# Will this change to a Trainium2 kernel pass its check?

The kernel runs 4 model parts in a row (aimv2, gmlpb, mamba370, rnnt) on the 8 cores of one Trainium2 chip. It is written with Tile and Bass and kept as a source tree under src/, which a build step joins into one file. The check builds it, runs it in the instruction-level simulator with the race detector on, and compares the outputs with a reference. The source before the change passes.

## The change

~~~diff
--- a/src/aimv2/attention.py
+++ b/src/aimv2/attention.py
@@ -9,7 +9,7 @@
 from src.common.lanes import Steps
 from src.common.pe import warm
 from src.common.section import behind, finished, section
-from src.gmlpb.position import pad, permute
+from src.gmlpb.position import Turn, pad, permute
 WEIGHTS = {1: "k", 2: "q", 5: "v"}
 FRONT = ("SQ0", "SQ1", "RT0", "SC0", "RT1", "T0", "SC1", "T1", "D0", "SQ2", "Wk", "D1", "RT2", "SC2", "k0a", "SQ3", "T2", "Wq", "RT3", "Ek0a",
          "D2", "q0a", "SC3", "SQ5", "T3", "Eq0a", "SQ4", "D3", "RT4", "SQ6", "SC4", "k0b", "SC5", "Ek0b", "T4", "SQ7", "q0b", "SQ8", "D4",
@@ -76,9 +76,13 @@
         s.need(nc.gpsimd, "SC9")
         own = own_rows(k, own_lane, pid)
         run(BACK)
-        warm(k, k.bank[0], 12)
+        turn = Turn(k)
+        turn.tiles(k.bank[0:4], 4)
+        warm(k, k.bank[4], 12)
+        turned = [turn.copy(*at) for at in ((nc.vector, k.dve), (nc.scalar, k.act)) * 2]
         s.need(nc.gpsimd, "V9", "q2")
         permute(k, range(4))
+        finished(k, "wposT", *turned[2:])
         finished(k, "send1a", s.at["PD1"])
         finished(k, "send1b", s.at["PD2"])
         finished(k, "recv2", (k.pool, padded))
--- a/src/aimv2/dense.py
+++ b/src/aimv2/dense.py
@@ -23,7 +23,7 @@
         k.stream.issue("wpg")
         ready = [own.last_turn(k.bank[6])]
         own.root()
-        turn.tiles(k.bank[4:6])
+        turn.tiles(k.bank[4:6], 0)
         for lane, c in ready:
             lane.hold(nc.tensor, c)
         gate_up.ahead(k, 0, (k.bank[0], k.bank[1]))
@@ -47,17 +47,14 @@
         nc.scalar.preload_act_table_set(LN_EXP)
         k.act(nc.scalar.activation(k["hf"][:], k["hdt"][:, 1, :], ACT.Exp))
         copied[0].hold(nc.tensor, copied[1])
-        k.dve.hold(nc.tensor, ready)
+        k.dve.hold(nc.tensor, ready[-2])
         halves = [(k.bank[b], slice(256 * i, 256 * i + 256)) for i, b in enumerate((0, 4))]
-        counts = [first_sums(k, 0, bank, cols=cols) for bank, cols in halves]
-        turn.tiles([k.bank[b] for b in (5, 7, 3, 6)])
+        counts = [first_sums(k, 0, bank, cols=cols, late=(gate_up.GROUPS[-1][0], ready[-1])) for bank, cols in halves]
         sums = gate_up.later(k, 0, (k.bank[1], k.bank[2]))
         ready = dense_in.norm_in(k, [lambda i=i, h=h: first_out(k, 0, *h, counts[i]) for i, h in enumerate(halves)], k.bank[4])
         k.stream.issue("down11")
         nc.scalar.preload_act_table_set(GELU)
         left = gate_up.later_out(k, 0, (k.bank[1], k.bank[2]), sums)
-        for engine, lane in ((nc.scalar, k.act), (nc.scalar, k.act), (nc.vector, k.dve), (nc.vector, k.dve)):
-            copied = turn.copy(engine, lane)
         k.io[0].hold(nc.tensor, rows)
         k.io[0].hold(nc.vector, rows)
         done = dense_in.second_half(k, ready, [k.bank[b] for b in (0, 4, 1)], left)
@@ -68,11 +65,10 @@
         finished(k, "gvn", (k.dve, send))
         nc.scalar.preload_act_table_set(GELU)
         banks = [k.bank[b] for b in (3, 6, 7, 5)]
-        copied[0].hold(nc.tensor, copied[1])
         k.act.hold(nc.tensor, done[0])
         counts = dense_in.first_half(k, banks)
         k.act.hold(nc.tensor, done[2])
-        turn.tiles(k.bank[0:2])
+        turn.tiles(k.bank[0:2], 2)
         sums = gate_up.later(k, 1, (k.bank[2], k.bank[4]))
         order_positions(k)
         dense_in.gelu_first(k, counts, banks)
--- a/src/aimv2/down.py
+++ b/src/aimv2/down.py
@@ -1,9 +1,11 @@
 from src.common.dims import ABC, ALU, D
 from src.common.section import finished
 TILES = 22
-def first_sums(k, n, bank, lo=0, hi=TILES, cols=slice(0, 512)):
+def first_sums(k, n, bank, lo=0, hi=TILES, cols=slice(0, 512), late=(TILES, 0)):
     nc = k.nc
     for f in range(lo, hi):
+        if f == late[0]:
+            k.dve.hold(nc.tensor, late[1])
         k.stream.ready(nc.tensor, f"down{n}{f // 8}")
         last = nc.tensor.matmul(bank[0:ABC, cols], k["hid"][:, f, 0:ABC], k[f"down{n}{f // 8}"][:, f % 8, cols], start=f == 0, stop=f == TILES - 1)
     return k.pe(last)
--- a/src/aimv2/gate_up.py
+++ b/src/aimv2/gate_up.py
@@ -66,5 +66,5 @@
         sg_read[g] = dve(nc.vector.tensor_tensor(hid[:, f0:f0 + cnt, 0:width], sg, view[1], ALU.mult))
         banks.give((act, c), (dve, sg_read[g]))
         behind(g)
-    return dve.n
+    return [sg_read[g] for g in range(len(GROUPS))]
 
--- a/src/gmlpb/dense_out.py
+++ b/src/gmlpb/dense_out.py
@@ -11,12 +11,13 @@
         gate = k["uT"][:].rearrange("p (c q) t -> p q c t", q=2)
         k.stream.ready(nc.tensor, "wout0", "wout1")
         for q in range(2):
-            if q:
-                dve.hold(nc.sync, c)
-                k.stream.issue("rin1")
-            c = dve(nc.vector.tensor_tensor(prod[:, 8 * q:8 * q + 8], k[f"recv3_{q}"][:], gate[:, q], ALU.mult))
-            dve.hold(nc.tensor, c)
             for core in range(8):
+                if core % 4 == 0:
+                    half = slice(core, core + 4)
+                    dve.hold(nc.tensor, dve(nc.vector.tensor_tensor(prod[:, 8 * q + core:8 * q + core + 4], k[f"recv3_{q}"][:, half], gate[:, q, half], ALU.mult)))
+                    if q == core == 0:
+                        dve.hold(nc.sync)
+                        k.stream.issue("rin1")
                 u = 2 * core + q
                 nc.tensor.matmul(k.bank[5][0:ABC, :], prod[:, 8 * q + core, :], k[f"wout{u // 8}"][:, u % 8, :], start=u == 0, stop=False)
         row = slice(96, 97)
--- a/src/gmlpb/position.py
+++ b/src/gmlpb/position.py
@@ -14,15 +14,14 @@
             k.stream.release(name, k.pool, c)
 class Turn:
     def __init__(self, k):
-        self.k, self.done, self.open = k, 0, []
-    def tiles(self, banks):
+        self.k, self.open = k, []
+    def tiles(self, banks, first):
         k = self.k
-        for bank in banks:
-            ps, t = bank[:].bitcast(BF16)[0:ABC, 0:768].rearrange("p (c t) -> p c t", c=8), self.done
+        for t, bank in enumerate(banks, first):
+            ps = bank[:].bitcast(BF16)[0:ABC, 0:768].rearrange("p (c t) -> p c t", c=8)
             for c in range(8):
                 last = k.nc.tensor.transpose(ps[:, c], k[f"wpp{t}"][:, c, :], k["ident"][0:ABC, 0:ABC])
             self.open.append((t, ps, k.pe(last)))
-            self.done += 1
     def copy(self, engine, lane):
         k = self.k
         t, ps, count = self.open.pop(0)
~~~

## Review

The change moves four wpp transposes from dense.py into attention.py, with banks 0 to 3 and a warm-up on bank 4, and splits several waits. In attention.py, what stands before and after the warm call, and which banks and lanes are in use there when the four new transposes would run?

~~~text
$ cat -n src/aimv2/attention.py | sed -n '1,80p'
1	from src.aimv2.attend import Attend
2	from src.aimv2.config import TILES
3	from src.aimv2.loads import gain, own_rows, qkv_weight, x_tile
4	from src.aimv2.norm import Norm
5	from src.aimv2.qkv import Heads
6	from src.aimv2.scores import Scores
7	from src.common import consts, vectors
8	from src.common.dims import LN_EXP
9	from src.common.lanes import Steps
10	from src.common.pe import warm
11	from src.common.section import behind, finished, section
12	from src.gmlpb.position import pad, permute
13	WEIGHTS = {1: "k", 2: "q", 5: "v"}
14	FRONT = ("SQ0", "SQ1", "RT0", "SC0", "RT1", "T0", "SC1", "T1", "D0", "SQ2", "Wk", "D1", "RT2", "SC2", "k0a", "SQ3", "T2", "Wq", "RT3", "Ek0a",
15	         "D2", "q0a", "SC3", "SQ5", "T3", "Eq0a", "SQ4", "D3", "RT4", "SQ6", "SC4", "k0b", "SC5", "Ek0b", "T4", "SQ7", "q0b", "SQ8", "D4",
16	         "T5", "Eq0b", "RT6", "M0_0", "SC6", "V0", "D5", "SC7", "T6", "M1_0", "R0_0", "D6", "SQ9", "V1", "T7", "RT8", "M2_0", "R1_0", "V2",
17	         "D7", "SC8", "M3_0", "R2_0", "SC9", "T8", "R3_0", "k1", "D8", "Ek1", "T9", "D9", "M0_1", "R0_1", "V3", "M1_1", "R1_1", "EV0", "V4",
18	         "M2_1", "R2_1", "V5", "M3_1", "R3_1", "k2", "Ek2", "V6", "M0_2", "R0_2", "M1_2", "R1_2", "V7", "M2_2", "R2_2", "M3_2", "R3_2",
19	         "EV1", "q1", "CL0", "CP0", "Eq1")
20	BACK = ("S0_0", "CN0", "S0_1", "B0_0", "B0_1", "M4_0", "X0_0", "R4_0", "V8", "X0_1", "M5_0", "R5_0", "V9", "S0_2", "EV2", "B0_2", "M6_0",
21	        "X0_2", "R6_0", "P0_0", "S0_3", "M7_0", "B0_3", "R7_0", "P0_1", "X0_3", "M4_1", "R4_1", "S0_4", "B0_4", "M5_1", "R5_1", "X0_4",
22	        "P0_2", "M6_1", "R6_1", "P0_3", "M7_1", "R7_1", "P0_4", "M4_2", "R4_2", "M5_2", "R5_2", "q2", "Eq2", "M6_2", "R6_2", "M7_2", "R7_2",
23	        "S1_0", "S1_1", "CL1", "M8_0", "CP1", "CN1", "NA0", "R8_0", "PL0", "B1_0", "PD0", "B1_1", "X1_0", "M9_0", "R9_0", "X1_1", "S1_2",
24	        "B1_2", "M8_1", "R8_1", "P1_0", "X1_2", "M9_1", "R9_1", "P1_1", "S1_3", "B1_3", "M8_2", "R8_2", "X1_3", "P1_2", "M9_2", "R9_2",
25	        "CL2", "S1_4", "B1_4", "P1_3", "CP2", "X1_4", "CN2", "S2_0", "P1_4", "B2_0", "X2_0", "NA1", "S2_1", "B2_1", "X2_1", "S2_2", "B2_2",
26	        "PL1", "X2_2", "PD1", "P2_0", "S2_3", "B2_3", "P2_1", "X2_3", "S2_4", "B2_4", "P2_2", "X2_4", "P2_3", "P2_4", "NA2", "PL2", "PD2")
27	def attention(k):
28	    nc = k.nc
29	    with section(k, "aimv2_attention"):
30	        s = Steps(k)
31	        norm, heads, scores = Norm(k, s), Heads(k, s), Scores(k, s, (6, 7))
32	        attend = Attend(k, s, scores)
33	        nc.scalar.preload_act_table_set(LN_EXP)
34	        ready = consts.first(k)
35	        ga, w, own_lane, vector_lane = k.io[TILES], dict(zip("kqv", k.io[TILES + 1:TILES + 4])), k.io[TILES + 4], k.io[TILES + 5]
36	        for i in range(TILES):
37	            x_tile(k, i)
38	            if i == 0:
39	                gain(k, ga)
40	            if i in WEIGHTS:
41	                qkv_weight(k, WEIGHTS[i], w[WEIGHTS[i]])
42	        k.stream.issue("up4")
43	        k.pool.hold(nc.tensor, ready)
44	        k.pool.hold(nc.scalar, ready)
45	        k.pool.hold(nc.vector, ready)
46	        warm(k, k.bank[7], 8)
47	        ga.hold(nc.gpsimd)
48	        s.mark("ga", k.pool, nc.gpsimd.tensor_copy(k["ga"][:], k["garows"][:]))
49	        heads.scale("v", w["v"], nc.gpsimd, k.pool)
50	        steps = {"SQ": norm.square, "RT": norm.root, "SC": norm.scale, "T": norm.turn, "D": norm.drain, "V": heads.values, "EV": heads.values_out,
51	                 "M": scores.rows, "R": scores.reduce, "CL": scores.close, "CP": scores.spread, "CN": scores.spread_out,
52	                 "S": attend.score, "B": attend.bias, "X": attend.weights, "P": attend.product, "NA": attend.normalize, "PL": attend.turn, "PD": attend.place}
53	        def run(names):
54	            for name in names:
55	                if name[0] == "W":
56	                    heads.scale(name[1], w[name[1]], nc.vector, k.dve)
57	                elif name[0] in "kq":
58	                    heads.project(name)
59	                elif name[0:2] in ("Ek", "Eq"):
60	                    heads.project_out(name[1:])
61	                else:
62	                    kind = name.rstrip("0123456789_")
63	                    steps[kind](*[int(n) for n in name[len(kind):].split("_")])
64	        pid = nc.gpsimd.partition_id()
65	        rows = vectors.load(k, vector_lane, pid)
66	        run(FRONT)
67	        s.need(nc.gpsimd, "SQ7")
68	        k.pool.hold(nc.gpsimd)
69	        k.pool(nc.gpsimd.memset(k["v"][:, :, 128:129], 1.0))
70	        k.pool.hold(nc.tensor)
71	        consts.rest(k)
72	        k.pool.hold(nc.gpsimd)
73	        padded = pad(k, nc.gpsimd, k.pool, "recv2")
74	        k.pool.hold(nc.gpsimd)
75	        permute(k, range(4, 8))
76	        s.need(nc.gpsimd, "SC9")
77	        own = own_rows(k, own_lane, pid)
78	        run(BACK)
79	        warm(k, k.bank[0], 12)
80	        s.need(nc.gpsimd, "V9", "q2")
~~~

In src/aimv2/dense.py the change drops the old middle turn.tiles and copies. What is the order there of holds, banks, Turn construction and finished calls before the change?

~~~text
$ cat -n src/aimv2/dense.py | sed -n '1,80p'
1	from src.aimv2 import gate_up
2	from src.aimv2.down import first_out, first_sums
3	from src.aimv2.project import Own
4	from src.common import vectors
5	from src.common.dims import ACT, GELU, LN_EXP, SILU
6	from src.common.section import finished, section
7	from src.gmlpb import dense_in
8	from src.gmlpb.loads import constants, order_positions
9	from src.gmlpb.position import Turn, pad
10	from src.mamba370 import weights
11	ISSUE = {1: "down01", 2: "win1", 4: "win2", 5: "win0"}
12	def dense(k):
13	    nc = k.nc
14	    with section(k, "aimv2_dense"):
15	        own, turn = Own(k), Turn(k)
16	        rows = constants(k, k.io[0])
17	        k.stream.issue("wzv")
18	        own.last_sums()
19	        own.sums(0)
20	        own.last_root()
21	        c = own.sums(1)
22	        k.pe.hold(nc.sync, c)
23	        k.stream.issue("wpg")
24	        ready = [own.last_turn(k.bank[6])]
25	        own.root()
26	        turn.tiles(k.bank[4:6])
27	        for lane, c in ready:
28	            lane.hold(nc.tensor, c)
29	        gate_up.ahead(k, 0, (k.bank[0], k.bank[1]))
30	        ready += own.turn((k.bank[7], k.bank[6]))
31	        gate_up.ahead(k, 1, (k.bank[2], k.bank[3]))
32	        k.stream.take(nc.vector)
33	        nc.scalar.preload_act_table_set(SILU)
34	        for _ in range(2):
35	            copied = turn.copy(nc.scalar, k.act)
36	        def behind(g):
37	            if g == 0:
38	                vectors.turn(k, k.bank[6:8])
39	                pad(k, nc.vector, k.dve, "wposT")
40	            if g in ISSUE:
41	                k.stream.issue(ISSUE[g])
42	            if g == 1:
43	                weights.halves(k)
44	            if 2 <= g <= 4:
45	                weights.fold(k, g - 2)
46	        ready = gate_up.gate_up(k, ready, behind)
47	        nc.scalar.preload_act_table_set(LN_EXP)
48	        k.act(nc.scalar.activation(k["hf"][:], k["hdt"][:, 1, :], ACT.Exp))
49	        copied[0].hold(nc.tensor, copied[1])
50	        k.dve.hold(nc.tensor, ready)
51	        halves = [(k.bank[b], slice(256 * i, 256 * i + 256)) for i, b in enumerate((0, 4))]
52	        counts = [first_sums(k, 0, bank, cols=cols) for bank, cols in halves]
53	        turn.tiles([k.bank[b] for b in (5, 7, 3, 6)])
54	        sums = gate_up.later(k, 0, (k.bank[1], k.bank[2]))
55	        ready = dense_in.norm_in(k, [lambda i=i, h=h: first_out(k, 0, *h, counts[i]) for i, h in enumerate(halves)], k.bank[4])
56	        k.stream.issue("down11")
57	        nc.scalar.preload_act_table_set(GELU)
58	        left = gate_up.later_out(k, 0, (k.bank[1], k.bank[2]), sums)
59	        for engine, lane in ((nc.scalar, k.act), (nc.scalar, k.act), (nc.vector, k.dve), (nc.vector, k.dve)):
60	            copied = turn.copy(engine, lane)
61	        k.io[0].hold(nc.tensor, rows)
62	        k.io[0].hold(nc.vector, rows)
63	        done = dense_in.second_half(k, ready, [k.bank[b] for b in (0, 4, 1)], left)
64	        nc.scalar.preload_act_table_set(LN_EXP)
65	        c = dense_in.norm_second(k, done)
66	        ready = dense_in.rstd_second(k, c)
67	        send = dense_in.scale_second(k, ready)
68	        finished(k, "gvn", (k.dve, send))
69	        nc.scalar.preload_act_table_set(GELU)
70	        banks = [k.bank[b] for b in (3, 6, 7, 5)]
71	        copied[0].hold(nc.tensor, copied[1])
72	        k.act.hold(nc.tensor, done[0])
73	        counts = dense_in.first_half(k, banks)
74	        k.act.hold(nc.tensor, done[2])
75	        turn.tiles(k.bank[0:2])
76	        sums = gate_up.later(k, 1, (k.bank[2], k.bank[4]))
77	        order_positions(k)
78	        dense_in.gelu_first(k, counts, banks)
79	        gelued = k.act.n
80	        for _ in range(2):
~~~

In src/gmlpb/position.py Turn loses its running count. What do permute, pad and Turn.copy read and write, and which tile index does copy use?

~~~text
$ cat -n src/gmlpb/position.py | sed -n '1,31p'
1	from src.common.dims import A, AB, ABC, BF16
2	def pad(k, engine, lane, name):
3	    return lane(engine.memset(k[name][ABC:128], 0.0))
4	def permute(k, tiles):
5	    g = k.nc.gpsimd
6	    for t in tiles:
7	        name = f"wp{t // 4}"
8	        k.stream.ready(g, name)
9	        src, out = k[name][:, t % 4, :], k[f"wpp{t}"]
10	        g.tensor_copy(out[:, :, 0:A].rearrange("p c (i j) -> p c i j", i=10), src[:, 0:480].rearrange("p (i c j) -> p c i j", i=10, c=8))
11	        g.tensor_copy(out[:, :, A:AB], src[:, 480:512].rearrange("p (c r) -> p c r", c=8))
12	        c = k.pool(g.tensor_copy(out[:, :, AB:ABC], src[:, 512:768].rearrange("p (c r) -> p c r", c=8)))
13	        if t % 4 == 3:
14	            k.stream.release(name, k.pool, c)
15	class Turn:
16	    def __init__(self, k):
17	        self.k, self.done, self.open = k, 0, []
18	    def tiles(self, banks):
19	        k = self.k
20	        for bank in banks:
21	            ps, t = bank[:].bitcast(BF16)[0:ABC, 0:768].rearrange("p (c t) -> p c t", c=8), self.done
22	            for c in range(8):
23	                last = k.nc.tensor.transpose(ps[:, c], k[f"wpp{t}"][:, c, :], k["ident"][0:ABC, 0:ABC])
24	            self.open.append((t, ps, k.pe(last)))
25	            self.done += 1
26	    def copy(self, engine, lane):
27	        k = self.k
28	        t, ps, count = self.open.pop(0)
29	        k.pe.hold(engine, count)
30	        copy = engine.copy if engine is k.nc.scalar else engine.tensor_copy
31	        return lane, lane(copy(k["wposT"][0:ABC, :, ABC * t:ABC * t + ABC], ps))
~~~

attention.py line 9 imports Steps from src/common/lanes.py, whose lanes carry the counts that hold waits on. How do hold, need and the counters work, and does hold with no count use the newest count?

~~~text
$ cat -n src/common/lanes.py | sed -n '1,42p'
1	class Lane:
2	    def __init__(self, tc, name):
3	        self.sem, self.n, self.seen = tc.alloc_semaphore(name), 0, {}
4	    def restart(self):
5	        self.n, self.seen = 0, {}
6	    def __call__(self, inst, by=1):
7	        inst.then_inc(self.sem, by)
8	        self.n += by
9	        return self.n
10	    def dma(self, inst):
11	        return self(inst, 16)
12	    def hold(self, engine, count=None):
13	        count = self.n if count is None else count
14	        if count > self.seen.get(engine.engine, 0):
15	            engine.wait_ge(self.sem, count)
16	            self.seen[engine.engine] = count
17	class Ring:
18	    def __init__(self, items):
19	        self.items, self.turn = list(items), -1
20	        self.credit = [None] * len(self.items)
21	    def take(self, *engines):
22	        self.turn += 1
23	        credit = self.credit[self.turn % len(self.items)]
24	        for lane, count in credit or ():
25	            for engine in engines:
26	                lane.hold(engine, count)
27	        return self.items[self.turn % len(self.items)]
28	    def give(self, *credit):
29	        self.credit[self.turn % len(self.items)] = credit
30	class Steps:
31	    def __init__(self, k):
32	        self.k, self.at, self.reader = k, {}, {}
33	    def need(self, engine, *names):
34	        for name in names:
35	            lane, count = self.at[name]
36	            lane.hold(engine, count)
37	    def mark(self, name, lane, inst):
38	        self.at[name] = (lane, lane(inst))
39	    def take(self, engine, buffer, reader):
40	        if buffer in self.reader:
41	            self.need(engine, self.reader[buffer])
42	        self.reader[buffer] = reader
~~~

attention.py line 11 imports from src/common/section.py, which defines finished and section. How do tiles get opened, released and handed on, and what does finished do with several lanes?

~~~text
$ cat -n src/common/section.py | sed -n '1,27p'
1	from contextlib import contextmanager
2	@contextmanager
3	def section(k, name):
4	    for lane in k.lanes:
5	        lane.restart()
6	    k.stream.restart()
7	    k.used, k.early, done = {}, {}, {}
8	    with k.tc.tile_critical(name=name, done=done):
9	        yield
10	        ends = [(lane, lane.n) for lane in k.lanes if lane.n and lane not in k.loose]
11	        for tensor_name, tensor in k.used.items():
12	            for lane, count in k.early.get(tensor_name, ends):
13	                done.setdefault((lane.sem, count), []).append(tensor[:])
14	        for lane in k.lanes:
15	            if lane.n:
16	                done.setdefault((lane.sem, lane.n), [])
17	    k.used = None
18	def finished(k, names, *at):
19	    for n in [names] if isinstance(names, str) else names:
20	        k.early[n] = at
21	def behind(k):
22	    t = k["scrap"]
23	    k.dve(k.nc.vector.memset(t[0:1, 0:1], 0.0))
24	    k.act(k.nc.scalar.copy(t[32:33, 0:1], k["eps"][32:33, :]))
25	    if k.pool.n:
26	        k.pool.hold(k.nc.gpsimd)
27	        k.pool(k.nc.gpsimd.memset(t[64:65, 0:1], 0.0))
~~~

The lines show Lane.hold waits only when a larger count is not yet seen, and the new transposes read wpp4 to wpp7, written by permute on gpsimd at attention.py line 75. The hazards so far: that wait on the tensor engine, banks 0 to 4 in attention, the wposT placement, and the split dve hold and the dropped copy hold in dense. position.py lines 10 to 12 write wpp tiles on gpsimd and line 31 writes wposT. Where in src are wposT and wpp placed, and which other lines name them or recv2?

~~~text
$ grep -rnE 'wposT|wpp|recv2|"wp[01{]' src
src/aimv2/dense.py:39:                pad(k, nc.vector, k.dve, "wposT")
src/aimv2/dense.py:84:        finished(k, "wposT", turned)
src/aimv2/attention.py:73:        padded = pad(k, nc.gpsimd, k.pool, "recv2")
src/aimv2/attention.py:84:        finished(k, "recv2", (k.pool, padded))
src/schedule.py:29:    exchange.send(k, (k["recv2"][0:ABC], k["gvn"][:].rearrange("p (s f) -> p s f", s=8), "R t S f -> S t R f"))
src/gmlpb/plan.py:7:    **{f"wpp{i}": (WPP[i], [ABC, CORES, ABC], BF16) for i in range(8)},
src/gmlpb/plan.py:9:    "wposT": (W + 20480, [128, CORES, T], BF16),
src/gmlpb/plan.py:22:    "recv2": (RECV + 2560, [128, CORES, 192], BF16),
src/gmlpb/loads.py:17:POSITION = [(f"wp{h}", [ABC, 4, T], _w_pos(h)) for h in range(2)]
src/gmlpb/position.py:7:        name = f"wp{t // 4}"
src/gmlpb/position.py:9:        src, out = k[name][:, t % 4, :], k[f"wpp{t}"]
src/gmlpb/position.py:23:                last = k.nc.tensor.transpose(ps[:, c], k[f"wpp{t}"][:, c, :], k["ident"][0:ABC, 0:ABC])
src/gmlpb/position.py:31:        return lane, lane(copy(k["wposT"][0:ABC, :, ABC * t:ABC * t + ABC], ps))
src/gmlpb/spatial.py:10:        recv, wposT, one = k["recv2"], k["wposT"], k["ones"]
src/gmlpb/spatial.py:18:                    mm = nc.tensor.matmul(ps[0:ABC, 0:384], recv[:, c, TILE * q:TILE * q + TILE], wposT[:, c, 384 * th:384 * th + 384], start=c == 0, stop=False)
~~~

attention.py imports Attend from src/aimv2/attend.py, whose steps are among those of BACK. Which banks, engines and lanes do score, bias, weights, product, normalize, turn and place use, and does the tensor engine wait on the pool lane there?

~~~text
$ cat -n src/aimv2/attend.py | sed -n '1,78p'
1	from src.aimv2.config import BLOCKS, CLASSES, SCALE
2	from src.aimv2.plan import PT
3	from src.aimv2.qkv import chunk
4	from src.common.dims import A, ACT, ALU, BF16, CORES, STEPS
5	PAIRS = ((0, 1), (2, 3))
6	SUMS = (4, 5)
7	class Attend:
8	    def __init__(self, k, s, scores):
9	        self.k, self.s, self.scores, self.pairs, self.slot = k, s, scores, 0, {}
10	    def score(self, b, g):
11	        k, s, nc, (c0, n) = self.k, self.s, self.k.nc, BLOCKS[b]
12	        s.need(nc.tensor, *sorted({chunk("q", t) for t in range(c0 // 128, (c0 + n) // 128)}), chunk("k", 2 * g))
13	        pair = self.slot[b, g] = PAIRS[self.pairs % 2]
14	        self.pairs += 1
15	        for i, bank in enumerate(pair):
16	            r = 2 * g + i
17	            s.take(nc.tensor, bank, f"X{b}_{g}")
18	            last = nc.tensor.matmul(k.bank[bank][:, 0:n], k["kT"][:, 128 * r:128 * r + 128], k["qT"][:, c0:c0 + n], start=True, stop=False)
19	        s.mark(f"S{b}_{g}", k.pe, last)
20	    def bias(self, b, g):
21	        k, s, nc, n = self.k, self.s, self.k.nc, BLOCKS[b][1]
22	        s.need(nc.tensor, f"CN{b}")
23	        for i, bank in enumerate(self.slot[b, g]):
24	            row = slice(32 * i, 32 * i + 1)
25	            last = nc.tensor.matmul(k.bank[bank][:, 0:n], k["ones"][row, :], k[f"nmb{b % 2}"][row, 0:n], start=False, stop=True)
26	        s.mark(f"B{b}_{g}", k.pe, last)
27	    def weights(self, b, g):
28	        k, s, nc, n = self.k, self.s, self.k.nc, BLOCKS[b][1]
29	        s.need(nc.scalar, f"B{b}_{g}")
30	        for i, bank in enumerate(self.slot[b, g]):
31	            slot = (2 * g + i + 2 * b) % PT
32	            s.take(nc.scalar, f"pT{slot}", f"P{b}_{g}")
33	            last = nc.scalar.activation(k[f"pT{slot}"][:, 0:n], k.bank[bank][:, 0:n], ACT.Exp, scale=SCALE)
34	        s.mark(f"X{b}_{g}", k.act, last)
35	    def product(self, b, g):
36	        k, s, nc, nt = self.k, self.s, self.k.nc, BLOCKS[b][1] // 128
37	        s.need(nc.tensor, f"X{b}_{g}", f"EV{g // 2}")
38	        if g == 0:
39	            for bank in SUMS:
40	                s.take(nc.tensor, bank, f"NA{b}")
41	        for i in range(2):
42	            r = 2 * g + i
43	            for t in range(nt):
44	                out = k.bank[SUMS[t // 2]][:, 256 * (t % 2):256 * (t % 2) + 129]
45	                last = nc.tensor.matmul(out, k[f"pT{(r + 2 * b) % PT}"][:, 128 * t:128 * t + 128], k["v"][:, r, 0:129], start=r == 0 and t % 2 == 0,
46	                                        stop=r == 9 and t % 2 == 1, skip_group_check=True)
47	        s.mark(f"P{b}_{g}", k.pe, last)
48	    def normalize(self, b):
49	        k, s, nc, nt = self.k, self.s, self.k.nc, BLOCKS[b][1] // 128
50	        s.need(nc.vector, f"P{b}_4")
51	        for h in range(nt // 2):
52	            k.dve(nc.vector.reciprocal(k["rinv"][:, 4 * b + 2 * h:4 * b + 2 * h + 2], k.bank[SUMS[h]][:].rearrange("p (t f) -> p t f", t=2)[:, :, 128]))
53	        k.dve.hold(nc.vector)
54	        s.take(nc.vector, "mixn", f"PL{b}")
55	        for t in range(nt):
56	            src = k.bank[SUMS[t // 2]][:, 256 * (t % 2):256 * (t % 2) + 128]
57	            last = nc.vector.tensor_scalar(k["mixn"][:, t, :], src, k["rinv"][:, 4 * b + t:4 * b + t + 1], None, ALU.mult)
58	        s.mark(f"NA{b}", k.dve, last)
59	    def turn(self, b):
60	        k, s, nc, nt = self.k, self.s, self.k.nc, BLOCKS[b][1] // 128
61	        s.need(nc.tensor, f"NA{b}")
62	        ps = self.scores.take(f"PL{b}", f"PD{b}")[:].bitcast(BF16)
63	        for t in range(nt):
64	            last = nc.tensor.transpose(ps[:, 128 * t:128 * t + 128], k["mixn"][:, t, :], k["ident"][:])
65	        s.mark(f"PL{b}", k.pe, last)
66	    def place(self, b):
67	        k, s, nc = self.k, self.s, self.k.nc
68	        s.need(nc.vector, f"PL{b}")
69	        ps = k.bank[self.scores.bank[f"PL{b}"]][:].bitcast(BF16)
70	        for blk, lo, cols, name, core, cores, off, w in CLASSES:
71	            if blk == b:
72	                out, cells = k[name][:, core:core + cores, off:off + w], ps[:, lo:lo + cols]
73	                if w == A:
74	                    out, cells = out.rearrange("p c (i j) -> p c i j", i=STEPS), cells.rearrange("p (i c j) -> p c i j", i=STEPS, c=CORES)
75	                else:
76	                    cells = cells.rearrange("p (c l) -> p c l", l=w)
77	                last = nc.vector.tensor_copy(out, cells)
78	        s.mark(f"PD{b}", k.dve, last)
~~~

The Attend steps show tensor waits on act and dve marks, but that file shows no tensor wait on a later pool count. Which lines of src hold, mark or count on the pool lane, so that it can be seen whether the tensor engine waits for permute of wpp4 to wpp7?

~~~text
$ grep -rnE 'pool|gpsimd' src
src/aimv2/attention.py:43:        k.pool.hold(nc.tensor, ready)
src/aimv2/attention.py:44:        k.pool.hold(nc.scalar, ready)
src/aimv2/attention.py:45:        k.pool.hold(nc.vector, ready)
src/aimv2/attention.py:47:        ga.hold(nc.gpsimd)
src/aimv2/attention.py:48:        s.mark("ga", k.pool, nc.gpsimd.tensor_copy(k["ga"][:], k["garows"][:]))
src/aimv2/attention.py:49:        heads.scale("v", w["v"], nc.gpsimd, k.pool)
src/aimv2/attention.py:64:        pid = nc.gpsimd.partition_id()
src/aimv2/attention.py:67:        s.need(nc.gpsimd, "SQ7")
src/aimv2/attention.py:68:        k.pool.hold(nc.gpsimd)
src/aimv2/attention.py:69:        k.pool(nc.gpsimd.memset(k["v"][:, :, 128:129], 1.0))
src/aimv2/attention.py:70:        k.pool.hold(nc.tensor)
src/aimv2/attention.py:72:        k.pool.hold(nc.gpsimd)
src/aimv2/attention.py:73:        padded = pad(k, nc.gpsimd, k.pool, "recv2")
src/aimv2/attention.py:74:        k.pool.hold(nc.gpsimd)
src/aimv2/attention.py:76:        s.need(nc.gpsimd, "SC9")
src/aimv2/attention.py:80:        s.need(nc.gpsimd, "V9", "q2")
src/aimv2/attention.py:84:        finished(k, "recv2", (k.pool, padded))
src/aimv2/loads.py:24:    lane.dma(nc.gpsimd.dma_start(out=abc[0:A, :], in_=x[0:480, :].rearrange("(i r) f -> i r f", i=10)[:, bass.ds(pid * 6, 6), :]))
src/aimv2/loads.py:26:        lane.dma(nc.gpsimd.dma_start(out=out, in_=x[lo:hi, :][bass.ds(pid * n, n), :]))
src/aimv2/loads.py:28:        lane.dma(nc.gpsimd.dma_start(out=d[D * n:D * n + D, :], in_=x[768:1280, 512 * n:512 * n + 512][bass.ds(pid * D, D), :]))
src/aimv2/loads.py:29:        lane.dma(nc.gpsimd.dma_start(out=k["gm_1"][D * n:D * n + D, :], in_=g[512 * n:512 * n + 512].partition_broadcast(D)))
src/aimv2/loads.py:30:    lane.dma(nc.gpsimd.dma_start(out=k["gm_0"][:], in_=g.partition_broadcast(ABC)))
src/schedule.py:34:    arrived = k.nc.gpsimd.tensor_copy(k["ghalf"][0:1, 0:1], k["recv4"][0:1, 0, 0, 0:1])
src/common/section.py:25:    if k.pool.n:
src/common/section.py:26:        k.pool.hold(k.nc.gpsimd)
src/common/section.py:27:        k.pool(k.nc.gpsimd.memset(t[64:65, 0:1], 0.0))
src/common/kit.py:22:        self.pe, self.act, self.dve, self.pool = self.engine_lanes = [Lane(tc, n) for n in ("pe", "act", "dve", "pool")]
src/common/consts.py:16:    k.nc.gpsimd.memset(k[name][:], value)
src/common/consts.py:18:    t, g = k[name][:], k.nc.gpsimd
src/common/consts.py:19:    c = k.pool(g.memset(t, 0.0))
src/common/consts.py:20:    k.pool.hold(g, c)
src/common/consts.py:22:        c = k.pool(g.affine_select(out=t, in_=t, compare_op=ALU.not_equal, fill=fill, base=shift, pattern=[[-1, 128]], channel_multiplier=1))
src/common/consts.py:23:        k.pool.hold(g, c)
src/common/consts.py:26:    t, g = k[name][:], k.nc.gpsimd
src/common/consts.py:27:    k.pool.hold(g, k.pool(g.memset(t, 1.0)))
src/common/consts.py:28:    k.pool(g.affine_select(out=t, in_=t, compare_op=ALU.is_ge, fill=0.0, base=0, pattern=[[1, 128]], channel_multiplier=-1))
src/common/consts.py:35:    t, g = k["heads"][:], k.nc.gpsimd
src/common/consts.py:36:    k.pool.hold(g, k.pool(g.memset(t, 0.0)))
src/common/consts.py:38:        k.pool.hold(g, k.pool(g.affine_select(out=t, in_=t, compare_op=ALU.not_equal, fill=1.0, base=shift, pattern=[[-1, 4]], channel_multiplier=1)))
src/common/vectors.py:22:    start = nc.gpsimd.dma_start
(47 lines in all)
~~~

The grep put wposT at W + 20480 in src/gmlpb/plan.py, and attention now writes it. Which tensors does src/aimv2/plan.py place for attention, and at which offsets, so that an overlap with wposT can be computed?

~~~text
$ cat -n src/aimv2/plan.py | sed -n '1,48p'
1	from src.aimv2.config import DIM, T, TILES
2	from src.common.arena import CONST, EXTRA, RECV
3	from src.common.arena import WORK as W
4	from src.common.dims import ABC, BF16, D, F32, OWN
5	XN, PT = 4, 8
6	PLAN = {
7	    "hT": (W, [128, 8, T], BF16),
8	    "wqkv": (W + 20480, [128, 3, 8, 128], BF16),
9	    "qT": (W + 26624, [128, T], BF16),
10	    "kT": (W + 29184, [128, T], BF16),
11	    "v": (W + 31744, [128, 10, 132], BF16),
12	    "garows": (W + 34400, [128, 8], BF16),
13	    "ga": (W + 34400 + 256, [128, 8], F32),
14	    "stats1": (W + 34688, [128, 2, 16], F32),
15	    "junk": (W + 34816, [128, DIM], BF16),
16	    "squares": (W + 31744, [128, DIM], BF16),
17	    **{f"xn{i}": (W + 36864 + 2048 * i, [128, DIM], BF16) for i in range(XN)},
18	    **{f"xt{i}": (W + 45056 + 2048 * i, [128, DIM], BF16) for i in range(TILES)},
19	    **{f"pT{i}": (W + 38912 + 1024 * i, [128, 512], BF16) for i in range(PT)},
20	    "diag": (W + 47104, [128, 4, 128], BF16),
21	    "nmb0": (W + 48128, [128, 512], BF16),
22	    "nmb1": (W + 49152, [128, 512], BF16),
23	    "mixn": (W + 50176, [128, 4, 128], BF16),
24	    "send1a": (RECV + 14848, [128, 8, ABC], BF16),
25	    "send1b": (EXTRA + 6144, [128, 8, D], BF16),
26	    "mx": (CONST + 5216, [128, 10, 4], F32),
27	    "nm": (CONST + 5376, [128, 10], F32),
28	    "rinv": (CONST + 5440, [128, 12], F32),
29	    "recv1a": (RECV, [128, 8, ABC], BF16),
30	    "recv1b": (RECV + 1536, [128, 8, D], BF16),
31	    "x1_0": (W, [ABC, DIM], F32),
32	    "x1_1": (W + 4096, [128, 512], F32),
33	    "h2_0": (W + 6144, [ABC, DIM], BF16),
34	    "h2_1": (W + 8192, [128, 512], BF16),
35	    "h2T": (W + 9216, [128, 8, OWN], BF16),
36	    "y0_0": (W + 12352, [ABC, DIM], BF16),
37	    "y0_1": (W + 14400, [128, 512], BF16),
38	    "stats2": (W + 15424, [128, 16], F32),
39	    "hid": (W + 32768, [128, 22, OWN], BF16),
40	    "sg0": (W + 39808, [128, 3, OWN], BF16),
41	    "sg1": (W + 40768, [128, 3, OWN], BF16),
42	    "dth": (W + 15488, [128, 5, D], BF16),
43	    "dpart": (W + 55968, [128, 5, D], F32),
44	    "xo_0": (W + 59136, [ABC, DIM], BF16),
45	    "xo_1": (W + 61184, [128, 512], BF16),
46	    "gm_0": (W + 62208, [ABC, DIM], BF16),
47	    "gm_1": (W + 64256, [128, 512], BF16),
48	}
~~~

The pool grep was cut at 40 of 47 lines; shown tensor holds on pool in attention.py are lines 43 and 70, both before permute at line 75. Which holds, of any lane, on the tensor engine stand in src?

~~~text
$ grep -rnE '(hold|need|ready|take|wait_ge)\((k\.|self\.k\.)?nc\.tensor|pool\.hold' src
src/aimv2/down.py:7:        k.stream.ready(nc.tensor, f"down{n}{f // 8}")
src/aimv2/down.py:20:            k.stream.ready(nc.tensor, f"down{n}{f // 8}")
src/aimv2/norm.py:32:        s.need(nc.tensor, f"SC{i}")
src/aimv2/norm.py:33:        s.take(nc.tensor, i % 2, f"D{i}")
src/aimv2/project.py:11:            k.stream.ready(nc.tensor, f"wo{h // 4}")
src/aimv2/project.py:31:        k.act.hold(nc.tensor, self.squared)
src/aimv2/project.py:37:        k.dve.hold(nc.tensor, self.last_scaled)
src/aimv2/project.py:56:            k.dve.hold(nc.tensor, self.scaled[n])
src/aimv2/dense.py:28:            lane.hold(nc.tensor, c)
src/aimv2/dense.py:49:        copied[0].hold(nc.tensor, copied[1])
src/aimv2/dense.py:50:        k.dve.hold(nc.tensor, ready)
src/aimv2/dense.py:61:        k.io[0].hold(nc.tensor, rows)
src/aimv2/dense.py:71:        copied[0].hold(nc.tensor, copied[1])
src/aimv2/dense.py:72:        k.act.hold(nc.tensor, done[0])
src/aimv2/dense.py:74:        k.act.hold(nc.tensor, done[2])
src/aimv2/attention.py:43:        k.pool.hold(nc.tensor, ready)
src/aimv2/attention.py:44:        k.pool.hold(nc.scalar, ready)
src/aimv2/attention.py:45:        k.pool.hold(nc.vector, ready)
src/aimv2/attention.py:68:        k.pool.hold(nc.gpsimd)
src/aimv2/attention.py:70:        k.pool.hold(nc.tensor)
src/aimv2/attention.py:72:        k.pool.hold(nc.gpsimd)
src/aimv2/attention.py:74:        k.pool.hold(nc.gpsimd)
src/aimv2/scores.py:10:        self.s.take(self.k.nc.tensor, b, reader)
src/aimv2/scores.py:14:        s.need(nc.tensor, chunk("q", t), *sorted({chunk("k", r) for r in range(c0 // 128, (c0 + n) // 128)}))
src/aimv2/scores.py:33:        s.need(k.nc.tensor, f"CL{b}")
src/aimv2/attend.py:12:        s.need(nc.tensor, *sorted({chunk("q", t) for t in range(c0 // 128, (c0 + n) // 128)}), chunk("k", 2 * g))
src/aimv2/attend.py:17:            s.take(nc.tensor, bank, f"X{b}_{g}")
src/aimv2/attend.py:22:        s.need(nc.tensor, f"CN{b}")
src/aimv2/attend.py:37:        s.need(nc.tensor, f"X{b}_{g}", f"EV{g // 2}")
src/aimv2/attend.py:40:                s.take(nc.tensor, bank, f"NA{b}")
src/aimv2/attend.py:61:        s.need(nc.tensor, f"NA{b}")
src/aimv2/qkv.py:20:        s.need(nc.tensor, "W" + name[0], *[f"D{i}" for i in range(c0 // 128, (c0 + n) // 128)])
src/aimv2/qkv.py:21:        s.take(nc.tensor, BANK[name], "E" + name)
src/aimv2/qkv.py:32:        s.need(nc.tensor, "Wv", f"D{i}")
src/aimv2/qkv.py:34:            s.take(nc.tensor, VBANK[g], f"EV{g}")
src/aimv2/gate_up.py:20:            k.stream.ready(k.nc.tensor, name)
src/aimv2/gate_up.py:52:        lane.hold(nc.tensor, c)
src/aimv2/gate_up.py:55:        pair = banks.take(nc.tensor)
src/common/section.py:26:        k.pool.hold(k.nc.gpsimd)
src/common/consts.py:20:    k.pool.hold(g, c)
(85 lines in all)
~~~

The section opens tile_critical with its own done map, so whether Tile adds waits between engines inside it decides the wpp4 to wpp7 read. What do the docs say of tile_critical?

~~~text
$ grep -rnE tile_critical docs
(library or docs, not printed)
~~~

02-tile.md line 118 says that Tile puts in no waits from one instruction of a tile_critical body to another. The change makes gate_up return the list of sg_read counts and lets first_sums wait for the late group. What is GROUPS in src/aimv2/gate_up.py, and what do the counts in sg_read cover?

~~~text
$ cat -n src/aimv2/gate_up.py | sed -n '1,69p'
1	from src.common.dims import ABC, ACT, ALU, D, OWN
2	from src.common.lanes import Ring
3	AHEAD = [(0, 3), (3, 3)]
4	WHOLE = [(6, 2)]
5	PART = [(8, 5), (13, 5), (18, 4)]
6	GROUPS = AHEAD + WHOLE + PART
7	LATER = [(8, 4), (12, 5), (17, 5)]
8	FIRST, LAST, ALL = (0, ABC), (ABC, D), (0, OWN)
9	def _weight(k, which, f):
10	    if f < 20:
11	        name = f"{('gate', 'up')[which]}{f // 4}"
12	        return name, k[name][:, :, 128 * (f % 4):128 * (f % 4) + 128]
13	    return "gu5", k["gu5"][:, which, :, 128 * (f - 20):128 * (f - 20) + 128]
14	def _sums(k, pair, tiles, tokens, width, free=True):
15	    (f0, cnt), (t0, n) = tiles, tokens
16	    for f in range(f0, f0 + cnt):
17	        counts = []
18	        for which in range(2):
19	            name, w = _weight(k, which, f)
20	            k.stream.ready(k.nc.tensor, name)
21	            at = width * (f - f0) + (t0 if width == OWN else 0)
22	            for kt in range(8):
23	                last = k.nc.tensor.matmul(pair[which][:, at:at + n], w[:, kt, :], k["h2T"][:, kt, t0:t0 + n], start=kt == 0, stop=kt == 7)
24	            if f == f0 + cnt - 1 or f % 4 == 3:
25	                counts.append(k.pe(last))
26	        if free and (f % 4 == 3 or f == 21):
27	            for m in ("gate", "up") if f < 20 else ():
28	                k.stream.release(f"{m}{f // 4}", k.pe, k.pe.n)
29	            if f == 21:
30	                k.stream.release("gu5", k.pe, k.pe.n)
31	    return counts
32	def ahead(k, g, pair):
33	    _sums(k, pair, AHEAD[g], LAST, OWN, False)
34	def later(k, g, pair):
35	    return _sums(k, pair, LATER[g], LAST, D)
36	def later_out(k, g, pair, counts):
37	    nc, (f0, cnt) = k.nc, LATER[g]
38	    view = [p[:, 0:D * cnt].rearrange("p (i t) -> p i t", t=D) for p in pair]
39	    th, part = k["dth"][:, 0:cnt], k["dpart"][:, 0:cnt]
40	    k.pe.hold(nc.scalar, counts[0])
41	    k.dve.hold(nc.scalar)
42	    c = k.act(nc.scalar.activation(th, view[0], ACT.Tanh, scale=0.5))
43	    k.act.hold(nc.vector, c)
44	    k.dve(nc.vector.scalar_tensor_tensor(part, th, 1.0, view[0], ALU.add, ALU.mult))
45	    k.pe.hold(nc.vector, counts[1])
46	    k.dve.hold(nc.vector)
47	    return k.dve(nc.vector.scalar_tensor_tensor(k["hid"][:, f0:f0 + cnt, ABC:OWN], part, 0.5, view[1], ALU.mult, ALU.mult))
48	def gate_up(k, ready, behind):
49	    nc, act, dve, hid = k.nc, k.act, k.dve, k["hid"]
50	    banks = Ring([(k.bank[2 * i], k.bank[2 * i + 1]) for i in range(2)])
51	    for lane, c in ready:
52	        lane.hold(nc.tensor, c)
53	    sg_read = {}
54	    for g, (f0, cnt) in enumerate(GROUPS):
55	        pair = banks.take(nc.tensor)
56	        tokens, width = (FIRST, OWN) if g < 2 else (ALL, OWN) if g < 3 else (FIRST, ABC)
57	        read = _sums(k, pair, (f0, cnt), tokens, width, g < 3)
58	        sg = k[f"sg{g % 2}"][:].rearrange("p i t -> p (i t)")[:, 0:width * cnt].rearrange("p (i t) -> p i t", t=width)
59	        view = [p[:, 0:width * cnt].rearrange("p (i t) -> p i t", t=width) for p in pair]
60	        k.pe.hold(nc.scalar, read[0])
61	        if g >= 2:
62	            dve.hold(nc.scalar, sg_read[g - 2])
63	        c = act(nc.scalar.activation(sg, view[0], ACT.Silu))
64	        act.hold(nc.vector, c)
65	        k.pe.hold(nc.vector, read[1])
66	        sg_read[g] = dve(nc.vector.tensor_tensor(hid[:, f0:f0 + cnt, 0:width], sg, view[1], ALU.mult))
67	        banks.give((act, c), (dve, sg_read[g]))
68	        behind(g)
69	    return dve.n
~~~

The open point is whether the unwaited tensor read of wpp4 to wpp7, last written at position.py lines 10 to 12, is what the check reports. Which result does the changed kernel give?

## Verdict

1. The change moves the transposes of wpp4 to wpp7 from dense to the end of attention, on banks 0 to 3, and copies them into wposT there.
2. gpsimd writes wpp4 to wpp7 at attention.py line 75 (position.py lines 10 to 12). Before, the section boundary ordered these writes before dense's transposes.
3. Now both sides lie in one tile_critical, where Tile puts in no waits from one instruction of the body to another. Turn.tiles holds no lane. The tensor engine's pool holds in attention.py are lines 43 and 70, both ahead of line 75. The pool marks are "ga" and "Wv", also earlier. The Attend steps of BACK wait on pe, act and dve marks, and no act or dve wait on a later pool count was read. This likely fires.
4. Banks 0 to 3: P2_3 and P2_4 wait for X2_3 and X2_4, the last readers. Bank 4: PL2 waits for NA2. Closed.
5. wposT at W + 20480 covers wqkv, qT, kT and part of v; the copies hold a pe count after the last matmuls that read them. Closed.
6. dense: ready[-2] covers bank 0, copied covers bank 4, and ready[-1] precedes f = 18 and bank 2. Closed.
7. Step 3 weighs most: a data race on wpp4, likely reported though the writes likely finish in time.

Forecast: data race.

## The check

~~~text
tile_stack_aimv2_gmlpb_mamba370_rnnt.py: 49 modules, 2102 lines
E   concourse.bass_interp.WorkerRaceCondition: Worker process crashed during simulation: 1 (exit code 1), 2 (exit code 1), 3 (exit code 1), 4 (exit code 1), 5 (exit code 1), 6 (exit code 1), 7 (exit code 1), 8 (exit code 1)
E   Worker 1 raised bass_rust.RaceCondition: Single-core race (core 0)
E   READ(timed_kernel/wpp4_697) without proper synchronization with prior op WRITE(timed_kernel/wpp4_697) which is Pool instruction #57, but this READ is only synchronized with Pool instructions through #40.
E   Prior Instruction I-698 :  PL TensorCopy wait:S[slot1]>=96 out=[dt.bfloat16@timed_kernel/wpp4_697_set:[[768, 96], [96, 8], [1, 60]]] in=[dt.bfloat16@timed_kernel/wp1_143_set:[[3072, 96], [6, 8], [48, 10], [1, 6]]]  layer=timed_kernel
E   Current Instruction I-1133 :  PE Matmult out=[dt.bfloat16@bank0_set:[[1024, 96], [1, 96]]] in=[dt.bfloat16@timed_kernel/ident_103_set:[[128, 96], [1, 96]], dt.bfloat16@timed_kernel/wpp4_697_set:[[768, 96], [1, 96]]] start_tensor_calc=True stop_tensor_calc=True is_transpose=True tile_size=(128, 128) tile_position=(0, 0)  layer=timed_kernel
E   Prior WRITE AP: PhysicalAccessPattern(ap=[[768, 96], [96, 8], [1, 60]], offset=0, dtype=dt.bfloat16, dynamic_ap_info=None, memref='timed_kernel/wpp4_697', memsetref='timed_kernel/wpp4_697_set', shape_register=None, bass_ap=None)
E   Current READ AP: PhysicalAccessPattern(ap=[[768, 96], [1, 96]], offset=0, dtype=dt.bfloat16, dynamic_ap_info=None, memref='timed_kernel/wpp4_697', memsetref='timed_kernel/wpp4_697_set', shape_register=None, bass_ap=None)
E   Shadow view of prior WRITE:255
E   Shadow view of current READ:590
E   Prior Instruction Traceback:
E     File "test_sim_stack_aimv2_gmlpb_mamba370_rnnt.py", line 1161, in test_tile_stack_aimv2_gmlpb_mamba370_rnnt
E       _rtest()
E     File "test_sim_stack_aimv2_gmlpb_mamba370_rnnt.py", line 867, in test_tile_stack_aimv2_gmlpb_mamba370_rnnt
E       _ret = tile_stack_aimv2_gmlpb_mamba370_rnnt_kernel(tc, ins, outs)
E     File "src/main.py:26, in tile_stack_aimv2_gmlpb_mamba370_rnnt_kernel
E       schedule__run(k)
E     File "src/schedule.py:25, in schedule__run
E       aimv2_attention__attention(k)
E     File "src/aimv2/attention.py:75, in aimv2_attention__attention
E       gmlpb_position__permute(k, range(4, 8))
E     File "src/gmlpb/position.py:10, in gmlpb_position__permute
E       g.tensor_copy(out[:, :, 0:common_dims__A].rearrange("p c (i j) -> p c i j", i=10), src[:, 0:480].rearrange("p (i c j) -> p c i j", i=10, c=8))
E   Current Instruction Traceback:
E     File "test_sim_stack_aimv2_gmlpb_mamba370_rnnt.py", line 1161, in test_tile_stack_aimv2_gmlpb_mamba370_rnnt
E       _rtest()
E     File "test_sim_stack_aimv2_gmlpb_mamba370_rnnt.py", line 867, in test_tile_stack_aimv2_gmlpb_mamba370_rnnt
E       _ret = tile_stack_aimv2_gmlpb_mamba370_rnnt_kernel(tc, ins, outs)
E     File "src/main.py:26, in tile_stack_aimv2_gmlpb_mamba370_rnnt_kernel
E       schedule__run(k)
E     File "src/schedule.py:25, in schedule__run
E       aimv2_attention__attention(k)
E     File "src/aimv2/attention.py:80, in aimv2_attention__attention
E       turn.tiles(k.bank[0:4], 4)
E     File "src/gmlpb/position.py:23, in tiles
E       last = k.nc.tensor.transpose(ps[:, c], k[f"wpp{t}"][:, c, :], k["ident"][0:common_dims__ABC, 0:common_dims__ABC])
E   caused by RuntimeError: in instruction I-1133: OpDebugInfo(OpDebugInfoData { op_name: None, tensorizer_id: None, filename: Some("tile_stack_aimv2_gmlpb_mamba370_rnnt.py"), lineno: Some(758), bass_funcname: Some("gmlpb_position__Turn.tiles"), kernel_name: Some("test_tile_stack_aimv2_gmlpb_mamba370_rnnt:timed_kernel"), 
E   (The other workers' errors are in this exception's `raised`, and on stderr.)
1 failed
~~~

## Finding the cause

The race detector names the PE read of wpp4 at position.py line 23, synchronized with Pool only through #40, against the permute write #57 from attention.py line 75. What do the last lines of the changed dense.py copy and mark finished for wposT, so that no second wait is missing?

~~~text
$ cat -n src/aimv2/dense.py | sed -n '60,83p'
60	        done = dense_in.second_half(k, ready, [k.bank[b] for b in (0, 4, 1)], left)
61	        nc.scalar.preload_act_table_set(LN_EXP)
62	        c = dense_in.norm_second(k, done)
63	        ready = dense_in.rstd_second(k, c)
64	        send = dense_in.scale_second(k, ready)
65	        finished(k, "gvn", (k.dve, send))
66	        nc.scalar.preload_act_table_set(GELU)
67	        banks = [k.bank[b] for b in (3, 6, 7, 5)]
68	        k.act.hold(nc.tensor, done[0])
69	        counts = dense_in.first_half(k, banks)
70	        k.act.hold(nc.tensor, done[2])
71	        turn.tiles(k.bank[0:2], 2)
72	        sums = gate_up.later(k, 1, (k.bank[2], k.bank[4]))
73	        order_positions(k)
74	        dense_in.gelu_first(k, counts, banks)
75	        gelued = k.act.n
76	        for _ in range(2):
77	            turned = turn.copy(nc.vector, k.dve)
78	        last = k.pe.n
79	        end = gate_up.later_out(k, 1, (k.bank[2], k.bank[4]), sums)
80	        finished(k, "wposT", turned)
81	        finished(k, ["bank0", "bank1"], turned, (k.pe, last))
82	        finished(k, "bank2", (k.dve, end), (k.pe, last))
83	        finished(k, "bank3", (k.act, gelued), (k.pe, last))
~~~

The race message gives PE as synchronized with Pool through #40 when it reads wpp4. What do lines 66 to 91 of the changed attention.py hold, as the place for the missing pool wait?

~~~text
$ cat -n src/aimv2/attention.py | sed -n '66,91p'
66	        run(FRONT)
67	        s.need(nc.gpsimd, "SQ7")
68	        k.pool.hold(nc.gpsimd)
69	        k.pool(nc.gpsimd.memset(k["v"][:, :, 128:129], 1.0))
70	        k.pool.hold(nc.tensor)
71	        consts.rest(k)
72	        k.pool.hold(nc.gpsimd)
73	        padded = pad(k, nc.gpsimd, k.pool, "recv2")
74	        k.pool.hold(nc.gpsimd)
75	        permute(k, range(4, 8))
76	        s.need(nc.gpsimd, "SC9")
77	        own = own_rows(k, own_lane, pid)
78	        run(BACK)
79	        turn = Turn(k)
80	        turn.tiles(k.bank[0:4], 4)
81	        warm(k, k.bank[4], 12)
82	        turned = [turn.copy(*at) for at in ((nc.vector, k.dve), (nc.scalar, k.act)) * 2]
83	        s.need(nc.gpsimd, "V9", "q2")
84	        permute(k, range(4))
85	        finished(k, "wposT", *turned[2:])
86	        finished(k, "send1a", s.at["PD1"])
87	        finished(k, "send1b", s.at["PD2"])
88	        finished(k, "recv2", (k.pool, padded))
89	        finished(k, list(vectors.PLAN), (vector_lane, rows))
90	        finished(k, ["xo_0", "xo_1", "gm_0", "gm_1"], (own_lane, own))
91	        behind(k)
~~~

The race that worker 1 reports is on wpp4. Do the lines of check.log that carry race or error messages name any other tensor besides wpp4?

~~~text
$ grep -rnE 'without proper synchronization|potentially conflicting|uninitialized' check.log
511:E   READ(timed_kernel/wpp4_697) without proper synchronization with prior op WRITE(timed_kernel/wpp4_697) which is Pool instruction #57, but this READ is only synchronized with Pool instructions through #40.
~~~

The one line of check.log that matches names wpp4, and dense.py line 80 closes wposT with the last dve copy. The missing order is between permute at attention.py line 75 and the transposes at line 80. Does a hold of the pool lane on the tensor engine before line 80 cure it?

The race detector names a PE read of wpp4 at position.py line 23, called from attention.py line 80, against the gpsimd write at position.py line 10, called from line 75. The write is Pool instruction #57, while PE is synchronized with Pool only through #40. The last tensor hold on the pool lane before the transposes is line 70, ahead of permute(k, range(4, 8)), and Turn.tiles takes no hold. Before the change the transposes of wpp4 to wpp7 stood in dense, and the boundary between the two critical sections ordered them after permute. The added line turn.tiles(k.bank[0:4], 4) puts the read in the same tile_critical as the write, where Tile puts in no waits from one instruction of the body to another. At that point the pool count is that of the last permute of tiles 4 to 7.

~~~diff
--- a/src/aimv2/attention.py
+++ b/src/aimv2/attention.py
@@ -77,6 +77,7 @@
         own = own_rows(k, own_lane, pid)
         run(BACK)
         turn = Turn(k)
+        k.pool.hold(nc.tensor)
         turn.tiles(k.bank[0:4], 4)
         warm(k, k.bank[4], 12)
         turned = [turn.copy(*at) for at in ((nc.vector, k.dve), (nc.scalar, k.act)) * 2]
~~~

The kernel likely passes: the tensor engine waits for the pool count of the last permute of wpp4 to wpp7, which gpsimd reaches without waiting on these transposes, so no cycle arises. The remaining risk is likely a second unordered access that the first race hid, for example in dense or dense_out.

~~~text
tile_stack_aimv2_gmlpb_mamba370_rnnt.py: 49 modules, 2103 lines
Relative error of output 0 in the simulator: 3.362e-03
Relative error of output 1 in the simulator: 5.368e-03
Relative error of output 2 in the simulator: 7.170e-03
Relative error of output 3 in the simulator: 8.425e-03
1 passed
~~~

## Why

The change moved the transposes of wpp4 to wpp7 from src/aimv2/dense.py into src/aimv2/attention.py, behind run(BACK). There they share one tile_critical body with permute(k, range(4, 8)) at line 75, which writes those tiles on gpsimd. According to 02-tile.md, Tile puts in no waits from one instruction of such a body to another. The last k.pool.hold(nc.tensor) ahead of the transposes, line 70, precedes that permute. The run raised RaceCondition: PE read wpp4 synchronized with Pool only through #40, while the write was #57. No race is printed for wpp5 to wpp7. With k.pool.hold(nc.tensor) added before turn.tiles, the check passed.

Here, transposes of wpp4 failed in the permute's own section without a later pool hold on the tensor engine, and held either in section aimv2_dense or behind such a hold.

Read before the verdict: src/aimv2/attention.py:1-80, src/aimv2/dense.py:1-80, src/gmlpb/position.py:1-31, src/common/lanes.py:1-42, src/common/section.py:1-27, src/aimv2/attend.py:1-78, src/aimv2/plan.py:1-48, src/aimv2/gate_up.py:1-69.
